# Will this change to a Trainium2 kernel pass its check?

The kernel runs 3 model parts in a row (gptneo, yuan, nllbd) on the 8 cores of one Trainium2 chip. It is written with Tile and Bass and kept as a source tree under src/, which a build step joins into one file. The check builds it, runs it in the instruction-level simulator with the race detector on, and compares the outputs with a reference. The source before the change passes.

## The change

~~~diff
--- a/src/nllbd/load.py
+++ b/src/nllbd/load.py
@@ -14,7 +14,7 @@
     out = [(k.at["mem"][:, :, :], k.ins["nllbd_mem"][:, :].rearrange("(p a) c -> p a c", a=3), None)]
     return out + [(k.at[n][:, :, :], tiles(k, n), None) for n in ("w_ck", "w_cv")]
 def loads(k):
-    out = [(k.at["w_att"][:, i, :, :], tiles(k, n), ("sc_pe", 2)) for i, n in enumerate(("w_q", "w_k", "w_v", "w_cq"))]
+    out = [(k.at["w_att"][:, i, :, :], tiles(k, n), ("got_mix", 16)) for i, n in enumerate(("w_q", "w_k", "w_v", "w_cq"))]
     for u, n, gate in ((0, "w_o", "got_y1"), (1, "w_co", "got_mix3")):
         src = k.ins[f"nllbd_{n}"][:, :].rearrange("(t p) n -> p t n", p=128)
         out += [(k.at["w_out"][:, u, t : t + 2, :], src[:, t : t + 2, :], (gate, 16)) for t in (0, 2, 4, 6)]
--- a/src/schedule.py
+++ b/src/schedule.py
@@ -20,7 +20,9 @@
     stream.batch(k, "small", load.small(k), k.act)
     stream.feed(k, 0, load.up(k) + load.down(k) + nllbd_load.memory(k))
     stream.feed(k, yuan.W_LOADS, yuan_load.projections(k), ahead=2)
-    stream.feed(k, yuan.KEY_LOADS, yuan_load.keys(k) + yuan_load.values(k))
+    keys_values = yuan_load.keys(k) + yuan_load.values(k)
+    stream.feed(k, yuan.KEY_LOADS, keys_values[:4], ahead=2)
+    stream.feed(k, yuan.KEY_LOADS + 4, keys_values[4:])
     stream.feed(k, nllbd.ATT_LOADS, nllbd_load.loads(k))
     consts.make(k)
     norm.emit(k)
@@ -65,7 +67,6 @@
     )
     merge.emit(k, 0, at["mixes3"], "got_mix3", [x])
     nllbd_norm.emit(k, 1, banks, [("merge_pe", 1), ("merge_pe", 2)])
-    merge.split(k)
     nllbd_project.cross(k)
     k.pe.wait_ge(sem["proj_act"], 3)
     vc = [at["vc"][:, j * 128 : j * 128 + 128] for j in range(3)]
@@ -73,6 +74,7 @@
         k, 1, at["qct"][:, :], at["kct"][:, :], vc, nllbd_vectors.own(k, "b_cv"), at["mixtc"][:, :], at["mixesc"][:, :, :],
         "got_mixc",
     )
+    merge.split(k)
     k.pe.wait_ge(sem["split"], 2)
     merge.emit(k, 1, at["mixesc"], "got_mixc", [at["x2hi"], at["x2lo"]])
     nllbd_norm.emit(k, 2, banks, [("merge_pe", 3), ("merge_pe", 4)])
--- a/src/yuan/load.py
+++ b/src/yuan/load.py
@@ -8,7 +8,7 @@
     return out
 def keys(k):
     past = blocks(k.ins["yuan_k_past"])
-    return [(k.at["kv"][:, n : n + 2, :], past[:, n : n + 2, :], None if n else ("got_y0t", 16)) for n in range(0, 32, 2)]
+    return [(k.at["kv"][:, n : n + 2, :], past[:, n : n + 2, :], ("got_y0t", 16) if n == 8 else None) for n in range(0, 32, 2)]
 def values(k):
     past = blocks(k.ins["yuan_v_past"])
     return [(k.at["kv"][:, n : n + 2, :], past[:, n : n + 2, :], ("kt_pe", n + 2)) for n in range(0, 32, 2)]
~~~

## Review

The diff moves merge.split in src/schedule.py, splits the KEY_LOADS feed with ahead=2, and moves the got_y0t gate in src/yuan/load.py. From the hunks at lines 20 and 65 of src/schedule.py, in which order is each engine's code emitted around both places?

~~~text
$ cat -n src/schedule.py | sed -n '1,80p'
1	from src.common import bias, consts, exchange, pe, stream
2	from src.gptneo import down, finish, load, norm, up
3	from src.nllbd import attend, memory, merge, mlp, project as nllbd_project
4	from src.nllbd import config as nllbd
5	from src.nllbd import finish as nllbd_finish
6	from src.nllbd import load as nllbd_load
7	from src.nllbd import norm as nllbd_norm
8	from src.nllbd import vectors as nllbd_vectors
9	from src.yuan import keys, output, project, rotate, scores, soft, values, vectors
10	from src.yuan import config as yuan
11	from src.yuan import load as yuan_load
12	def store(k):
13	    flat = [k.at[f"y{i}_all"][:, :, :].rearrange("p a c -> p (a c)") for i in range(3)]
14	    for f in range(4):
15	        k.act.dma_start(k.outs[0][f::4, :], flat[0][32 * f : 32 * f + 32, :])
16	    k.sp.dma_start(k.outs[2][:, :], flat[2])
17	    k.sp.dma_start(k.outs[1][:, :], flat[1])
18	def gptneo_layer(k):
19	    stream.batch(k, "rows", load.rows(k), k.act)
20	    stream.batch(k, "small", load.small(k), k.act)
21	    stream.feed(k, 0, load.up(k) + load.down(k) + nllbd_load.memory(k))
22	    stream.feed(k, yuan.W_LOADS, yuan_load.projections(k), ahead=2)
23	    stream.feed(k, yuan.KEY_LOADS, yuan_load.keys(k) + yuan_load.values(k))
24	    stream.feed(k, nllbd.ATT_LOADS, nllbd_load.loads(k))
25	    consts.make(k)
26	    norm.emit(k)
27	    stream.batch(k, "cos", yuan_load.small(k), k.pool)
28	    stream.batch(k, "small3", nllbd_load.small(k), k.pool)
29	    consts.later(k)
30	    up.emit(k)
31	    down.emit(k)
32	    vectors.emit(k)
33	    nllbd_vectors.emit(k)
34	    finish.emit(k)
35	    memory.emit(k)
36	def yuan_layer(k):
37	    project.emit(k)
38	    rotate.emit(k)
39	    bias.make(k)
40	    consts.causal(k, nllbd.NEG)
41	    stream.batch(k, "w_o", yuan_load.w_o(k), k.pool)
42	    exchange.gather(k, k.at["y0_all"][:, :, :], k.at["y0"][:, :], "got_y0")
43	    for n in range(34):
44	        if n < 32:
45	            keys.emit(k, n)
46	        if n >= 2:
47	            scores.emit(k, n - 2)
48	    soft.emit(k)
49	    values.emit(k)
50	    output.emit(k)
51	def nllbd_layer(k):
52	    at, sem = k.at, k.sem
53	    x = at["y1_all"][:, 0:4, :].rearrange("p a c -> p (a c)")
54	    banks = [k.bank[4][:, :], k.bank[5][:, :]]
55	    pe.warm(k, 0, 10, at["w_o"][:, 0:2, :].rearrange("p t n -> p (t n)"))
56	    k.pe.wait_ge(sem["got_y1"], exchange.ALL)
57	    k.pe.wait_ge(sem["causal"], 2)
58	    nllbd_norm.emit(k, 0, [x[:, 0:512], x[:, 512:1024]], [("got_y1", exchange.ALL)] * 2)
59	    nllbd_project.own(k)
60	    k.pe.wait_ge(sem["proj_act"], 2)
61	    k.pe.wait_ge(sem["proj_dve"], 1)
62	    attend.emit(
63	        k, 0, at["qkt"][:, 0:128], at["qkt"][:, 128:256], [at["v3"]], nllbd_vectors.own(k, "b_v"),
64	        at["mixt3"][:, :], at["mixes3"][:, :, :], "got_mix3",
65	    )
66	    merge.emit(k, 0, at["mixes3"], "got_mix3", [x])
67	    nllbd_norm.emit(k, 1, banks, [("merge_pe", 1), ("merge_pe", 2)])
68	    merge.split(k)
69	    nllbd_project.cross(k)
70	    k.pe.wait_ge(sem["proj_act"], 3)
71	    vc = [at["vc"][:, j * 128 : j * 128 + 128] for j in range(3)]
72	    attend.emit(
73	        k, 1, at["qct"][:, :], at["kct"][:, :], vc, nllbd_vectors.own(k, "b_cv"), at["mixtc"][:, :], at["mixesc"][:, :, :],
74	        "got_mixc",
75	    )
76	    k.pe.wait_ge(sem["split"], 2)
77	    merge.emit(k, 1, at["mixesc"], "got_mixc", [at["x2hi"], at["x2lo"]])
78	    nllbd_norm.emit(k, 2, banks, [("merge_pe", 3), ("merge_pe", 4)])
79	    merge.keep(k)
80	    nllbd_finish.own_columns(k)
~~~

src/schedule.py shows all four feeds issued at lines 21 to 24, before norm.emit, and merge.split at line 68 ahead of nllbd_project.cross. The feeds at lines 22 and 23 lead to src/common/stream.py. What does ahead=2 change there, on which engine's queue do the gates wait, and how are the load semaphores indexed?

~~~text
$ cat -n src/common/stream.py | sed -n '1,40p'
1	from src.common.names import LOAD, RING
2	def feed(k, first, loads, ahead=4):
3	    for i, (dst, src, gate) in enumerate(loads, first):
4	        if gate:
5	            k.sp.wait_ge(k.sem[gate[0]], gate[1])
6	        if i >= ahead:
7	            k.sp.wait_ge(k.sem[f"ring{(i - ahead) % RING}"], LOAD * ((i - ahead) // RING + 1))
8	        k.sp.dma_start(dst, src).then_inc(k.sem[f"ring{i % RING}"], LOAD)
9	def batch(k, sem, loads, engine):
10	    for dst, src in loads:
11	        engine.dma_start(dst, src).then_inc(k.sem[sem], 16)
~~~

src/common/stream.py lines 4 to 8 put gate waits, ring waits and DMA starts in program order on k.sp; ahead=2 only tightens the ring wait. The diff names k.at["kv"] and "w_att", so placement decides. The arena file is likely in src/common; where is SBUF memory for those tiles assigned, and by which rule?

~~~text
$ cat -n src/common/arena.py | sed -n '1,60p'
1	from math import prod
2	from src.common.names import BF16, F32
3	BASE, END = 16512, 229344
4	A = BASE
5	B = A + 65536
6	D = B + 65536
7	E = D + 24576
8	LANES = (
9	    (A, 65536, (("w_up", [128, 16, 1024], BF16), ("w_down", [128, 8, 2048], BF16))),
10	    (B + 40960, 24576, (
11	        ("x", [128, 2048], BF16), ("h", [128, 2048], BF16), ("ht", [128, 16, 128], BF16),
12	        ("hidt", [128, 8, 128], BF16), ("part", [128, 8, 256], BF16), ("parts", [128, 8, 256], BF16),
13	        ("b_up", [1, 1024], BF16),
14	    )),
15	    (B + 40960, 512, (("y0sq", [128, 256], BF16),)),
16	    (A, 65536, (("kv", [128, 32, 1024], BF16),)),
17	    (B, 65536, (("kt", [128, 32, 1024], BF16),)),
18	    (B, 2048, (("gb3", [6, 1024], BF16),)),
19	    (D, 24576, (("w_qkv", [128, 3, 8, 512], BF16),)),
20	    (B + 2048, 38912, (
21	        ("mem", [128, 3, 1024], BF16), ("memt", [128, 8, 384], BF16), ("w_ck", [128, 8, 128], BF16), ("w_cv", [128, 8, 128], BF16),
22	        ("gb_rows", [32, 128], BF16), ("x_own", [128, 256], BF16),
23	    )),
24	    (D, 24576, (("pick", [8, 8, 128], BF16), ("causal", [128, 128], BF16))),
25	    (B, 65536, (
26	        ("w_att", [128, 4, 8, 128], BF16), ("w_out", [128, 2, 8, 1024], BF16), ("w_up3", [128, 8, 512], BF16),
27	        ("w_down3", [128, 4, 1024], BF16),
28	    )),
29	    (A, 65536, (
30	        ("h3", [128, 1024], BF16), ("ht3", [128, 8, 128], BF16), ("stats3", [128, 2, 6], F32), ("mv3", [128, 2], F32),
31	        ("rstd3", [128, 1], F32), ("qkt", [128, 256], BF16), ("qct", [128, 128], BF16), ("v3", [128, 128], BF16),
32	        ("p3", [128, 2, 384], BF16), ("inv3", [128, 2, 128], BF16), ("pt3", [128, 2, 384], BF16), ("shift3", [128, 2], F32),
33	        ("tot3", [128, 2], F32), ("mixt3", [128, 128], BF16), ("mixtc", [128, 128], BF16), ("x2hi", [128, 1024], BF16), ("x2lo", [128, 1024], BF16),
34	        ("x3", [128, 1024], F32), ("hidt3", [128, 512], BF16), ("part3", [128, 8, 128], BF16), ("x3_own", [128, 128], F32),
35	        ("y2", [128, 128], BF16),
36	    )),
37	    (E, 8192, (*((f"turn{i}", [128, 256], F32) for i in (1, 2, 3, 4)),)),
38	    (E, 8192, (
39	        ("p0", [128, 128], F32), ("p1", [128, 128], F32), ("pn", [128, 256], BF16), ("pt", [128, 256], BF16),
40	        ("pd", [128, 8, 256], BF16),
41	    )),
42	    (E, 8192, (("y1_all", [128, 8, 256], BF16),)),
43	    (E + 8192, 16384, (("spread", [128, 8, 1024], BF16),)),
44	    (E + 8192, 16384, (
45	        ("mixes3", [128, 8, 128], BF16), ("mixesc", [128, 8, 128], BF16), ("parts3", [128, 8, 128], BF16),
46	        ("y2_all", [128, 8, 128], BF16),
47	    )),
48	    (E + 24576, END - E - 24576, (
49	        ("ident", [128, 128], BF16), ("perm", [128, 128], BF16), ("unperm", [128, 128], BF16), ("ones", [1, 128], BF16), ("mhalf", [128, 1], F32),
50	        ("gb", [128, 32], F32), ("b_down", [1, 256], BF16),
51	        ("g_next", [1, 256], BF16), ("turns", [1, 192], BF16), ("g_next32", [128, 2], F32), ("stats", [128, 4, 6], F32), ("mv", [128, 2], F32),
52	        ("rstd", [128, 1], F32), ("y0", [128, 256], BF16),
53	        ("msg0", [128, 129], F32), ("msgs0", [128, 8, 129], F32), ("y0_all", [128, 8, 256], BF16),
54	        ("w_o", [128, 16, 256], BF16), ("cos", [128, 128], F32), ("sin", [128, 64], F32),
55	        ("ms", [128, 1], F32), ("rs", [128, 1], F32), ("q16", [128, 256], BF16), ("v16", [128, 256], BF16),
56	        ("s_new", [128, 2], F32), ("p_new", [128, 2], F32), ("shift", [128, 2], F32), ("sum", [128, 2], F32), ("tot", [128, 2], F32),
57	        ("own8", [128, 8], F32), ("rsq", [128, 1], F32), ("diag0", [128, 128], BF16), ("diag1", [128, 128], BF16),
58	        ("mixt", [128, 256], BF16), ("mixes", [128, 8, 256], BF16), ("y1", [128, 256], BF16),
59	        ("gb3f", [128, 6, 8], F32), ("own3t", [128, 7], F32), ("up3t", [128, 4], F32),
60	        ("kct", [128, 384], BF16), ("vc", [128, 384], BF16), ("own3", [7, 128], BF16), ("wide3", [2, 1024], BF16), ("up3", [4, 128], BF16),
~~~

The arena puts kv over w_up and w_down at A (lines 9, 16), 2048 bytes per block, so kv blocks 0 to 7, the four loads now ungated, lie on w_up 0 to 7; w_att lies on kt at B (lines 17, 26). From the src/yuan/load.py hunk, which gates precede the key loads on k.sp?

~~~text
$ cat -n src/yuan/load.py | sed -n '1,30p'
1	def blocks(past):
2	    return past[:, :, :, :].rearrange("(g f) h (p r) e -> (f h p) g (r e)", f=4, r=8)
3	def projections(k):
4	    out = []
5	    for c, n in enumerate("qkv"):
6	        src = k.ins[f"yuan_w_{n}"][:, :].rearrange("(r p i) n -> p r (i n)", p=128, i=2)
7	        out += [(k.at["w_qkv"][:, c, r : r + 4, :], src[:, r : r + 4, :], None) for r in (0, 4)]
8	    return out
9	def keys(k):
10	    past = blocks(k.ins["yuan_k_past"])
11	    return [(k.at["kv"][:, n : n + 2, :], past[:, n : n + 2, :], None if n else ("got_y0t", 16)) for n in range(0, 32, 2)]
12	def values(k):
13	    past = blocks(k.ins["yuan_v_past"])
14	    return [(k.at["kv"][:, n : n + 2, :], past[:, n : n + 2, :], ("kt_pe", n + 2)) for n in range(0, 32, 2)]
15	def small(k):
16	    cos, sin = k.ins["yuan_cos"][0:1, :], k.ins["yuan_sin"][0:1, :]
17	    return [(k.at["turns"][:, 64 * i : 64 * i + 64], src) for i, src in enumerate((cos, cos, sin))]
18	def w_o(k):
19	    src = k.ins["yuan_w_o"][:, :].rearrange("(t p) n -> p t n", p=128)
20	    return [(k.at["w_o"][:, t : t + 4, :], src[:, t : t + 4, :]) for t in (0, 4, 8, 12)]
~~~

From the names got_y0t, got_mix, sc_pe, kt_pe and ring in the diff and stream.py, who increments and who waits on each of them across src?

~~~text
$ grep -rnE 'got_y0t|got_mix\b|"sc_pe|kt_pe|up_pe|"ring|ring\{|RING|ALL =|LOAD =|_LOADS|"split"|"w_up"' src
src/gptneo/down.py:2:from src.common.names import ACT, LOAD, RING
src/gptneo/down.py:7:        i = config.DOWN_LOADS + j
src/gptneo/down.py:8:        k.pe.wait_ge(sem[f"ring{i % RING}"], LOAD * (i // RING + 1))
src/gptneo/norm.py:6:    k.dve.wait_ge(sem["ring0"], LOAD)
src/gptneo/config.py:5:X_LOADS = 0
src/gptneo/config.py:6:UP_LOADS = 1
src/gptneo/config.py:7:DOWN_LOADS = 9
src/gptneo/config.py:8:END_LOADS = 17
src/gptneo/up.py:1:from src.common.names import ACT, LOAD, RING
src/gptneo/up.py:7:        i = config.UP_LOADS + t // 2
src/gptneo/up.py:8:        k.pe.wait_ge(sem[f"ring{i % RING}"], LOAD * (i // RING + 1))
src/gptneo/up.py:16:                at["w_up"][:, t, j * 128 : j * 128 + 128], at["ht"][:, t, :],
src/gptneo/up.py:27:            mm.then_inc(sem["up_pe"], 1)
src/gptneo/up.py:29:        k.act.wait_ge(sem["up_pe"], half + 1)
src/gptneo/finish.py:33:    exchange.gather(k, at["msgs0"][:, :, :], at["msg0"][:, :], "got_y0t")
src/gptneo/load.py:3:SMALL = 4
src/gptneo/load.py:7:    return out + [(k.at["w_up"][:, t : t + 2, :], w[:, t : t + 2, :], None) for t in range(0, 16, 2)]
src/nllbd/config.py:1:from src.gptneo.config import END_LOADS as MEM_LOADS
src/nllbd/config.py:2:from src.yuan.config import LAST_LOADS
src/nllbd/config.py:6:ATT_LOADS = LAST_LOADS
src/nllbd/config.py:7:O_LOADS = LAST_LOADS + 4, LAST_LOADS + 8
src/nllbd/config.py:8:UP_LOADS = LAST_LOADS + 12
src/nllbd/config.py:9:DOWN_LOADS = LAST_LOADS + 14
src/nllbd/config.py:15:    **{f"nllbd_{n}": (None, EIGHT) for n in ("w_q", "w_k", "w_v", "w_cq", "w_ck", "w_cv", "w_up")},
src/nllbd/mlp.py:2:from src.common.names import ACT, LOAD, OP, RING
src/nllbd/mlp.py:6:    for i in range(config.UP_LOADS, config.UP_LOADS + 4):
src/nllbd/mlp.py:7:        k.pe.wait_ge(sem[f"ring{i % RING}"], LOAD * (i // RING + 1))
src/nllbd/project.py:1:from src.common.names import ACT, LOAD, OP, RING
src/nllbd/project.py:5:    for i in range(config.ATT_LOADS, config.ATT_LOADS + 4):
src/nllbd/project.py:6:        k.pe.wait_ge(sem[f"ring{i % RING}"], LOAD * (i // RING + 1))
src/nllbd/merge.py:2:from src.common.names import ACT, LOAD, OP, RING
src/nllbd/merge.py:14:            i = config.O_LOADS[u] + t // 2
src/nllbd/merge.py:16:                k.pe.wait_ge(sem[f"ring{i % RING}"], LOAD * (i // RING + 1))
src/nllbd/merge.py:25:        k.dve.tensor_tensor(at["x2lo"][:, cols], k.bank[4 + n][:, :], at["x2hi"][:, cols], OP.subtract).then_inc(sem["split"], 1)
src/nllbd/memory.py:2:from src.common.names import ACT, LOAD, RING
src/nllbd/memory.py:6:    for i in range(config.MEM_LOADS, config.MEM_LOADS + 3):
src/nllbd/memory.py:7:        k.pe.wait_ge(sem[f"ring{i % RING}"], LOAD * (i // RING + 1))
src/nllbd/load.py:10:SMALL = 16
src/nllbd/load.py:17:    out = [(k.at["w_att"][:, i, :, :], tiles(k, n), ("sc_pe", 2)) for i, n in enumerate(("w_q", "w_k", "w_v", "w_cq"))]
src/nllbd/load.py:21:    up, down = tiles(k, "w_up"), k.ins["nllbd_w_down"][:, :].rearrange("(t p) n -> p t n", p=128)
(83 lines in all)
~~~

yuan/load.py lines 7 and 11 show no gate on projections, while got_y0t stood before all key loads; the grep shows up.py line 16 reading w_up, but it was truncated, so other semaphores' lists remain incomplete. Following that w_up line: in src/gptneo/up.py, in what order does the PE read w_up blocks, and what is the last reader of blocks 0 to 7?

~~~text
$ cat -n src/gptneo/up.py | sed -n '1,45p'
1	from src.common.names import ACT, LOAD, RING
2	from src.gptneo import config
3	from src.gptneo.load import SMALL
4	def emit(k):
5	    at, sem = k.at, k.sem
6	    for t in range(16):
7	        i = config.UP_LOADS + t // 2
8	        k.pe.wait_ge(sem[f"ring{i % RING}"], LOAD * (i // RING + 1))
9	        if t // 4 % 2 == 0:
10	            k.pe.wait_ge(sem["n1_act"], t // 8 * 4 + t % 4 + 1)
11	        else:
12	            k.pe.wait_ge(sem["n1_dve"], 12 + t // 8 * 4 + t % 4 + 1)
13	        for j in range(8):
14	            k.pe.matmul(
15	                k.bank[4 + j // 4][:, j % 4 * 128 : j % 4 * 128 + 128],
16	                at["w_up"][:, t, j * 128 : j * 128 + 128], at["ht"][:, t, :],
17	                start=t == 0 and j % 4 == 0, stop=False, skip_group_check=True,
18	            )
19	    k.pe.wait_ge(sem["small"], 16 * SMALL)
20	    for j in range(8):
21	        mm = k.pe.matmul(
22	            k.bank[4 + j // 4][:, j % 4 * 128 : j % 4 * 128 + 128],
23	            at["b_up"][:, j * 128 : j * 128 + 128], at["ones"][:, :],
24	            start=False, stop=j % 4 == 3, skip_group_check=True,
25	        )
26	        if j % 4 == 3:
27	            mm.then_inc(sem["up_pe"], 1)
28	    for half in range(2):
29	        k.act.wait_ge(sem["up_pe"], half + 1)
30	        k.act.activation(
31	            at["hidt"][:, 4 * half : 4 * half + 4, :], k.bank[4 + half][:, :].rearrange("p (j n) -> p j n", j=4),
32	            ACT.Gelu_apprx_tanh,
33	        ).then_inc(sem["up_act"], 1)
~~~

up.py lines 6 to 18 read w_up t 0 to 15 on the PE; up_pe is raised at line 27, after all sixteen. Hazard one: kv 0 to 7 overwrites w_up with no PE wait. From the feed of load.up and load.down in schedule.py line 21, does any gate in src/gptneo/load.py make k.sp wait for the PE?

~~~text
$ cat -n src/gptneo/load.py | sed -n '1,25p'
1	from concourse import bass
2	from src.gptneo import config
3	SMALL = 4
4	def up(k):
5	    w = k.ins["gptneo_w_up"][:, :].rearrange("(t p) n -> p t n", p=128)
6	    out = [(k.at["x"][:, :], k.ins["gptneo_x"][:, :], None)]
7	    return out + [(k.at["w_up"][:, t : t + 2, :], w[:, t : t + 2, :], None) for t in range(0, 16, 2)]
8	def down(k):
9	    w = k.ins["gptneo_w_down"][:, :].rearrange("(t p) n -> p t n", p=128)
10	    return [(k.at["w_down"][:, j, :], w[:, j, :], None) for j in range(8)]
11	def rows(k):
12	    g, b = k.ins["gptneo_g_m"][:], k.ins["gptneo_b_m"][:]
13	    return [
14	        (k.at["gb_rows"][0:16, :], g.rearrange("(t p) -> t p", p=128)),
15	        (k.at["gb_rows"][16:32, :], b.rearrange("(t p) -> t p", p=128)),
16	    ]
17	def small(k):
18	    pid = k.act.partition_id()
19	    x = k.ins["gptneo_x"][:, bass.ds(pid * config.COLS, config.COLS)]
20	    return [
21	        (k.at["b_up"][:, :], k.ins["gptneo_b_up"][:].unsqueeze(0)),
22	        (k.at["b_down"][:, :], k.ins["gptneo_b_down"][:].unsqueeze(0)),
23	        (k.at["g_next"][:, :], k.ins["yuan_g_a"][:].unsqueeze(0)),
24	        (k.at["x_own"][:, :], x),
25	    ]
~~~

src/gptneo/load.py lines 6 to 10 give x, w_up and w_down loads a None gate, so none makes k.sp wait for the PE. From schedule.py line 21 the same feed also carries nllbd_load.memory. Do the gates in src/nllbd/load.py contain any PE semaphore before the keys, and what follows on k.sp after the w_att gate?

~~~text
$ cat -n src/nllbd/load.py | sed -n '1,30p'
1	from src.nllbd import config
2	def small(k):
3	    vec = lambda n: k.ins[f"nllbd_{n}"][:]
4	    out = []
5	    for u, n in enumerate(config.NORMS):
6	        out += [(k.at["gb3"][2 * u + i : 2 * u + i + 1, :], vec(f"{c}_{n}").unsqueeze(0)) for i, c in enumerate("gb")]
7	    out += [(k.at["own3"][i : i + 1, :], vec(n).unsqueeze(0)) for i, n in enumerate(config.OWN)]
8	    out += [(k.at["wide3"][i : i + 1, :], vec(n).unsqueeze(0)) for i, n in enumerate(config.WIDE)]
9	    return out + [(k.at["up3"][:, :], vec("b_up").rearrange("(j n) -> j n", n=128))]
10	SMALL = 16
11	def tiles(k, n, t=8):
12	    return k.ins[f"nllbd_{n}"][:, :].rearrange("(p t) n -> p t n", t=t)
13	def memory(k):
14	    out = [(k.at["mem"][:, :, :], k.ins["nllbd_mem"][:, :].rearrange("(p a) c -> p a c", a=3), None)]
15	    return out + [(k.at[n][:, :, :], tiles(k, n), None) for n in ("w_ck", "w_cv")]
16	def loads(k):
17	    out = [(k.at["w_att"][:, i, :, :], tiles(k, n), ("sc_pe", 2)) for i, n in enumerate(("w_q", "w_k", "w_v", "w_cq"))]
18	    for u, n, gate in ((0, "w_o", "got_y1"), (1, "w_co", "got_mix3")):
19	        src = k.ins[f"nllbd_{n}"][:, :].rearrange("(t p) n -> p t n", p=128)
20	        out += [(k.at["w_out"][:, u, t : t + 2, :], src[:, t : t + 2, :], (gate, 16)) for t in (0, 2, 4, 6)]
21	    up, down = tiles(k, "w_up"), k.ins["nllbd_w_down"][:, :].rearrange("(t p) n -> p t n", p=128)
22	    out += [(k.at["w_up3"][:, t : t + 4, :], up[:, t : t + 4, :], None) for t in (0, 4)]
23	    return out + [(k.at["w_down3"][:, t : t + 2, :], down[:, t : t + 2, :], None) for t in (0, 2)]
~~~

nllbd/load.py lines 14 and 15 gate mem, w_ck and w_cv with None, so no PE semaphore precedes the keys; after w_att come w_out loads gated by got_y1 and got_mix3. Remaining are all k.sp users, the raisers of ring, and got_mix and sc_pe from the diff: where does each stand?

~~~text
$ grep -rnE '\.sp\b|nc\.sync|then_inc\(.*ring|"got_mix"|"sc_pe"|all_engine_barrier|\("kv"|LANES' src
src/nllbd/load.py:17:    out = [(k.at["w_att"][:, i, :, :], tiles(k, n), ("sc_pe", 2)) for i, n in enumerate(("w_q", "w_k", "w_v", "w_cq"))]
src/schedule.py:16:    k.sp.dma_start(k.outs[2][:, :], flat[2])
src/schedule.py:17:    k.sp.dma_start(k.outs[1][:, :], flat[1])
src/schedule.py:90:        k.sp.wait_ge(k.sem["got_y0"], exchange.ALL)
src/schedule.py:91:        k.sp.wait_ge(k.sem["got_y1"], exchange.ALL)
src/schedule.py:92:        k.sp.wait_ge(k.sem["got_y2"], exchange.ALL)
src/schedule.py:94:            k.sp.clobber_nop([k.sp.lower_ap(k.at[name][:, :, :])])
src/common/kit.py:7:        self.pool, self.sp = tc.nc.gpsimd, tc.nc.sync
src/common/arena.py:8:LANES = (
src/common/arena.py:16:    (A, 65536, (("kv", [128, 32, 1024], BF16),)),
src/common/arena.py:65:    for base, room, tensors in LANES:
src/common/stream.py:5:            k.sp.wait_ge(k.sem[gate[0]], gate[1])
src/common/stream.py:7:            k.sp.wait_ge(k.sem[f"ring{(i - ahead) % RING}"], LOAD * ((i - ahead) // RING + 1))
src/common/stream.py:8:        k.sp.dma_start(dst, src).then_inc(k.sem[f"ring{i % RING}"], LOAD)
src/common/names.py:12:    "sc_pe", "soft_dve", "soft_act", "pv_pe", "mix_act", "w_o", "o_pe", "o_act",
src/common/names.py:13:    "got_mix", "got_y1",
src/yuan/soft.py:11:        k.dve.wait_ge(sem["sc_pe"], h + 1)
src/yuan/output.py:6:    exchange.gather(k, at["mixes"][:, :, :], at["mixt"][:, :], "got_mix")
src/yuan/output.py:11:    k.pe.wait_ge(sem["got_mix"], exchange.ALL)
src/yuan/scores.py:17:            mm.then_inc(sem["sc_pe"], 1)
~~~

The grep shows ring raised in stream.py line 8 only, and k.sp otherwise used in schedule.py lines 16 to 17 and 90 to 94. got_mix is raised through exchange.gather at output.py line 6, and line 11 waits for exchange.ALL. From that call in src/common/exchange.py: is got_mix 16 the full exchange.ALL?

~~~text
$ cat -n src/common/exchange.py | sed -n '1,40p'
1	ALL = 16
2	SENT = 16
3	def gather(k, out, src, sem):
4	    k.pool.remote_dma_broadcast_einops(out, src, k.sem[sem], k.sem["sent"], repeat="R p c -> S p R c")
5	def scatter(k, out, src, sem):
6	    k.pool.remote_dma_broadcast_einops(out, src, k.sem[sem], k.sem["sent"], rearrange="R p S c -> S p R c")
~~~

exchange.py line 1 sets ALL = 16, so got_mix 16 in the diff equals output.py's full wait. The second hazard is the move of merge.split past attend.emit(1); the earlier grep placed split in merge.py line 25, reading bank[4 + n]. In src/nllbd/merge.py, which banks and semaphores do emit and split use, on which engines?

~~~text
$ cat -n src/nllbd/merge.py | sed -n '1,45p'
1	from src.common import bias, exchange, pe
2	from src.common.names import ACT, LOAD, OP, RING
3	from src.nllbd import config
4	HALVES = slice(0, 512), slice(512, 1024)
5	def emit(k, u, mixes, arrived, x):
6	    at, sem = k.at, k.sem
7	    for n, cols in enumerate(HALVES):
8	        pairs = [bias.along_columns(k, at["wide3"], u, cols)] + [(at["ident"][:, :], part[:, cols]) for part in x]
9	        pe.chain(k, k.bank[4 + n][:, :], pairs, stop=False)
10	    pe.warm(k, 0, 8 - 2 * u, at["w_o"][:, 0:2, :].rearrange("p t n -> p (t n)"))
11	    k.pe.wait_ge(sem[arrived], exchange.ALL)
12	    for n, cols in enumerate(HALVES):
13	        for t in range(8):
14	            i = config.O_LOADS[u] + t // 2
15	            if n == 0 and t % 2 == 0:
16	                k.pe.wait_ge(sem[f"ring{i % RING}"], LOAD * (i // RING + 1))
17	            mm = pe.chain(k, k.bank[4 + n][:, :], [(mixes[:, t, :], at["w_out"][:, u, t, cols])], start=False, stop=t == 7)
18	        mm.then_inc(sem["merge_pe"], 1)
19	def split(k):
20	    at, sem = k.at, k.sem
21	    for n, cols in enumerate(HALVES):
22	        k.act.wait_ge(sem["merge_pe"], n + 1)
23	        k.act.activation(at["x2hi"][:, cols], k.bank[4 + n][:, :], ACT.Copy).then_inc(sem["split_act"], 1)
24	        k.dve.wait_ge(sem["split_act"], n + 1)
25	        k.dve.tensor_tensor(at["x2lo"][:, cols], k.bank[4 + n][:, :], at["x2hi"][:, cols], OP.subtract).then_inc(sem["split"], 1)
26	def keep(k):
27	    for n, cols in enumerate(HALVES):
28	        k.act.wait_ge(k.sem["merge_pe"], n + 3)
29	        k.act.activation(k.at["x3"][:, cols], k.bank[4 + n][:, :], ACT.Copy).then_inc(k.sem["keep"], 1)
~~~

merge.py lines 19 to 25 read banks 4 and 5 on ACT and DVE; lines 7 to 9 overwrite them on the PE after the split wait at schedule.py line 76. The moved split now stands behind cross and attend.emit(1). From those calls, which lines in src/nllbd could write banks 4 or 5 or wait for split?

~~~text
$ grep -rnE 'bank\[|split|pe\.warm|^def |x2hi|x2lo' src/nllbd
src/nllbd/norm.py:6:def emit(k, u, halves, ready):
src/nllbd/norm.py:24:def wait_tile(k, u, t):
src/nllbd/mlp.py:4:def up(k):
src/nllbd/mlp.py:12:                k.bank[j % 2][:, j // 2 * 128 : j // 2 * 128 + 128], at["w_up3"][:, t, j * 128 : j * 128 + 128],
src/nllbd/mlp.py:18:        out, pre = at["hidt3"][:, j * 128 : j * 128 + 128], k.bank[j % 2][:, j // 2 * 128 : j // 2 * 128 + 128]
src/nllbd/mlp.py:26:def down(k):
src/nllbd/mlp.py:33:            mm = pe.chain(k, k.bank[2 + n][:, :], [pair], start=t == 0, stop=t == 3)
src/nllbd/mlp.py:37:    k.act.activation(part[:, 0:512], k.bank[2][:, :], ACT.Copy).then_inc(sem["mlp_act"], 1)
src/nllbd/mlp.py:39:    k.dve.tensor_copy(part[:, 512:1024], k.bank[3][:, :]).then_inc(sem["mlp_dve"], 1)
src/nllbd/project.py:3:def own(k):
src/nllbd/project.py:11:            mm = k.pe.matmul(k.bank[c][:, 0:128], lhst, rhs, start=n == 0, stop=n == 7)
src/nllbd/project.py:16:        at["qkt"][:, 0:128], k.bank[0][:, 0:128], ACT.Identity, bias=vectors.own(k, "b_q"), scale=config.SCALE
src/nllbd/project.py:20:        at["qkt"][:, 128:256], k.bank[1][:, 0:128], vectors.own(k, "b_k"), None, op0=OP.add
src/nllbd/project.py:23:    k.act.activation(at["v3"][:, :], k.bank[2][:, 0:128], ACT.Copy).then_inc(sem["proj_act"], 1)
src/nllbd/project.py:24:def cross(k):
src/nllbd/project.py:28:        mm = k.pe.matmul(k.bank[0][:, 0:128], at["w_att"][:, 3, t, :], at["ht3"][:, t, :], start=n == 0, stop=n == 7)
src/nllbd/project.py:32:        at["qct"][:, :], k.bank[0][:, 0:128], ACT.Identity, bias=vectors.own(k, "b_cq"), scale=config.SCALE
src/nllbd/merge.py:5:def emit(k, u, mixes, arrived, x):
src/nllbd/merge.py:9:        pe.chain(k, k.bank[4 + n][:, :], pairs, stop=False)
src/nllbd/merge.py:10:    pe.warm(k, 0, 8 - 2 * u, at["w_o"][:, 0:2, :].rearrange("p t n -> p (t n)"))
src/nllbd/merge.py:17:            mm = pe.chain(k, k.bank[4 + n][:, :], [(mixes[:, t, :], at["w_out"][:, u, t, cols])], start=False, stop=t == 7)
src/nllbd/merge.py:19:def split(k):
src/nllbd/merge.py:23:        k.act.activation(at["x2hi"][:, cols], k.bank[4 + n][:, :], ACT.Copy).then_inc(sem["split_act"], 1)
src/nllbd/merge.py:24:        k.dve.wait_ge(sem["split_act"], n + 1)
src/nllbd/merge.py:25:        k.dve.tensor_tensor(at["x2lo"][:, cols], k.bank[4 + n][:, :], at["x2hi"][:, cols], OP.subtract).then_inc(sem["split"], 1)
src/nllbd/merge.py:26:def keep(k):
src/nllbd/merge.py:29:        k.act.activation(k.at["x3"][:, cols], k.bank[4 + n][:, :], ACT.Copy).then_inc(k.sem["keep"], 1)
src/nllbd/vectors.py:6:def emit(k):
src/nllbd/vectors.py:7:    at, sem, bank = k.at, k.sem, k.bank[3]
src/nllbd/vectors.py:11:        vectors.columns(k, bank[:, 6 * t : 6 * t + 6], at["gb3"], 8, t)
src/nllbd/vectors.py:12:    vectors.columns(k, bank[:, 48:55], at["own3"], 1, 0)
src/nllbd/vectors.py:13:    vectors.columns(k, bank[:, 56:60], at["up3"], 1, 0).then_inc(sem["vec_pe"], 1)
src/nllbd/vectors.py:15:    k.dve.tensor_copy(at["gb3f"][:, :, :], bank[:, 0:48].rearrange("p (t u) -> p u t", u=6)).then_inc(sem["vec_dve"], 1)
src/nllbd/vectors.py:16:    k.dve.tensor_copy(at["up3t"][:, :], bank[:, 56:60]).then_inc(sem["vec_dve"], 1)
src/nllbd/vectors.py:17:    k.dve.tensor_copy(at["own3t"][:, :], bank[:, 48:55]).then_inc(sem["vec_dve"], 1)
src/nllbd/vectors.py:23:def own(k, name):
src/nllbd/memory.py:4:def emit(k):
src/nllbd/memory.py:23:    keys = k.bank[7][:, 0:384]
src/nllbd/memory.py:27:        mm = pe.chain(k, k.bank[6][:, a * 128 : a * 128 + 128], pairs)
src/nllbd/memory.py:32:    k.dve.tensor_copy(at["vc"][:, :], k.bank[6][:, 0:384]).then_inc(sem["mem_dve"], 1)
(56 lines in all)
~~~

The last grep shows cross using bank 0 (project.py line 28), while the list stopped at 40 of 56 lines and showed no line of src/nllbd/attend.py; attend.emit(1)'s banks stay open. The kv overwrite of w_up has both sides read: no PE wait stands before it on k.sp. Does the race detector report this pair?

## Verdict

1. The change lets kv blocks 0 to 7 load without got_y0t (new gate at n == 8), gates w_att with got_mix and moves merge.split behind attend.emit(1).
2. arena.py lines 9 and 16 place w_up and kv at A, with 2048 bytes per block in both. Thus kv 0 to 7 covers w_up 0 to 7, which the PE reads in up.py lines 14 to 18.
3. Before, got_y0t 16 stood ahead of the first key load on k.sp (yuan/load.py line 11). Now the earlier loads have gate None: x, w_up, w_down (gptneo/load.py lines 6 to 10), mem, w_ck, w_cv (nllbd/load.py lines 14 and 15), projections (yuan/load.py line 7). The ring waits concern loads alone, since stream.py line 8 raises ring. ahead=2 therefore adds no PE order; up_pe (up.py line 27) is not waited for on k.sp.
4. w_att: got_mix 16 equals exchange.ALL (exchange.py line 1), so the full mix exchange precedes it; soft.py line 11 waits for sc_pe. The links between soft and the exchange were not read, so this is likely safe.
5. merge.split: banks 4 and 5 are rewritten after the split wait (schedule.py line 76); cross uses bank 0. attend.emit(1)'s banks were not shown, so this stays open, with less weight.
6. Point 3 weighs most: the DMA write and PE reads of w_up are unordered, a data race even if the loads arrive late in time.

Forecast: data race.

## The check

~~~text
tile_stack_gptneo_yuan_nllbd.py: 39 modules, 1056 lines
E   concourse.bass_interp.WorkerRaceCondition: Worker process crashed during simulation: 1 (exit code 1), 2 (exit code 1), 3 (exit code 1), 4 (exit code 1), 5 (exit code 1), 6 (exit code 1), 7 (exit code 1), 8 (exit code 1)
E   Worker 1 raised bass_rust.RaceCondition: Single-core race (core 0)
E   WRITE(timed_kernel/kv_104) without proper synchronization with prior op READ(timed_kernel/w_up_94) which is PE instruction #18, but this WRITE is only synchronized with PE instructions through #0. The current op is SDMA packets on HWDGE queue of SP (qSPDynamicHW) engines 0,1,2,3,4,5,6,7,8,9,10,11,12,13,14,15 (#26 on engine 0).
E   Prior Instruction I-481 :  PE Matmult wait:S[n1_act]>=1 out=[dt.float32@bank4_set:[[512, 128], [1, 128]]] in=[dt.bfloat16@timed_kernel/ht_98_set:[[2048, 128], [1, 128]], dt.bfloat16@timed_kernel/w_up_94_set:[[16384, 128], [1, 128]]] start_tensor_calc=True stop_tensor_calc=False tile_size=(128, 128) tile_position=(0, 0)  layer=timed_kernel
E   Current Instruction I-260 :  SP DMACopy wait:S[ring0]>=64 out=[dt.bfloat16@timed_kernel/kv_104_set:[[32768, 128], [1024, 2], [1, 1024]]] in=[dt.bfloat16@yuan_k_past_set:[[1024, 128], [131072, 2], [1, 1024]]] queue=qSPDynamicHW mode=Copy oob_is_err=True cce_op=AluOpType.bypass single_packet=False ant_dge_precooked=True  update:S[ring2]+=16 layer=timed_kernel
E   Prior READ AP: PhysicalAccessPattern(ap=[[16384, 128], [1, 128]], offset=0, dtype=dt.bfloat16, dynamic_ap_info=None, memref='timed_kernel/w_up_94', memsetref='timed_kernel/w_up_94_set', shape_register=None, bass_ap=None)
E   Current WRITE AP: PhysicalAccessPattern(ap=[[32768, 128], [1024, 2], [1, 1024]], offset=0, dtype=dt.bfloat16, dynamic_ap_info=None, memref='timed_kernel/kv_104', memsetref='timed_kernel/kv_104_set', shape_register=None, bass_ap=None)
E   Shadow view of prior READ:98
E   Shadow view of current WRITE:9
E   Prior Instruction Traceback:
E     File "test_sim_stack_gptneo_yuan_nllbd.py", line 1161, in test_tile_stack_gptneo_yuan_nllbd
E       _rtest()
E     File "test_sim_stack_gptneo_yuan_nllbd.py", line 867, in test_tile_stack_gptneo_yuan_nllbd
E       _ret = tile_stack_gptneo_yuan_nllbd_kernel(tc, ins, outs)
E     File "src/main.py:13, in tile_stack_gptneo_yuan_nllbd_kernel
E       schedule__run(k)
E     File "src/schedule.py:88, in schedule__run
E       schedule__gptneo_layer(k)
E     File "src/schedule.py:32, in schedule__gptneo_layer
E       gptneo_up__emit(k)
E     File "src/gptneo/up.py:14, in gptneo_up__emit
E       k.pe.matmul(
E   Current Instruction Traceback:
E     File "test_sim_stack_gptneo_yuan_nllbd.py", line 1161, in test_tile_stack_gptneo_yuan_nllbd
E       _rtest()
E     File "test_sim_stack_gptneo_yuan_nllbd.py", line 867, in test_tile_stack_gptneo_yuan_nllbd
E       _ret = tile_stack_gptneo_yuan_nllbd_kernel(tc, ins, outs)
E     File "src/main.py:13, in tile_stack_gptneo_yuan_nllbd_kernel
E       schedule__run(k)
E     File "src/schedule.py:88, in schedule__run
E       schedule__gptneo_layer(k)
E     File "src/schedule.py:24, in schedule__gptneo_layer
E       common_stream__feed(k, yuan_config__KEY_LOADS, keys_values[:4], ahead=2)
E     File "src/common/stream.py:8, in common_stream__feed
E       k.sp.dma_start(dst, src).then_inc(k.sem[f"ring{i % common_names__RING}"], common_names__LOAD)
E   caused by RuntimeError: in instruction I-260: OpDebugInfo(OpDebugInfoData { op_name: None, tensorizer_id: None, filename: Some("tile_stack_gptneo_yuan_nllbd.py"), lineno: Some(179), bass_funcname: Some("common_stream__feed"), kernel_name: Some("test_tile_stack_gptneo_yuan_nllbd:timed_kernel"), 
E   (The other workers' errors are in this exception's `raised`, and on stderr.)
1 failed
~~~

## Finding the cause

The output confirms it: kv (SP, stream.py line 8, key load) writes over w_up still read by a PE matmul from up.py line 14. A replacement gate needs a semaphore raised after those reads. up.py line 27 raises up_pe; who else raises, waits on or resets it anywhere in src?

~~~text
$ grep -rnE 'up_pe|sem_clear|\.clear|split_act|n1_act' src
src/gptneo/norm.py:33:                k.act.activation(out, tile, ACT.Identity, bias=bias, scale=gain).then_inc(sem["n1_act"], 1)
src/gptneo/up.py:10:            k.pe.wait_ge(sem["n1_act"], t // 8 * 4 + t % 4 + 1)
src/gptneo/up.py:27:            mm.then_inc(sem["up_pe"], 1)
src/gptneo/up.py:29:        k.act.wait_ge(sem["up_pe"], half + 1)
src/nllbd/merge.py:23:        k.act.activation(at["x2hi"][:, cols], k.bank[4 + n][:, :], ACT.Copy).then_inc(sem["split_act"], 1)
src/nllbd/merge.py:24:        k.dve.wait_ge(sem["split_act"], n + 1)
src/common/names.py:8:    "n1_dve", "n1_pe", "n1_act", "up_pe", "up_act", "down_pe", "down_act", "down_dve",
src/common/names.py:15:    "at_pe", "at_dve", "at_act", "merge_pe", "split_act", "split", "keep", "mlp_pe", "mlp_act", "mlp_dve", "own3", "fin_pe", "fin_dve",
~~~

up_pe is raised only at up.py line 27 and waited on only at up.py line 29, with no clear found in src, so it fits as a gate. Still open is the merge.split move in schedule.py: in src/nllbd/attend.py, which banks does attend.emit use, and what would ACT or DVE wait for there?

~~~text
$ cat -n src/nllbd/attend.py | sed -n '1,70p'
1	from src.common import exchange, pe, softmax
2	from src.common.names import ACT, OP
3	def emit(k, u, qt, kt, values, bias, mixt, mixes, arrived):
4	    at, sem, keys = k.at, k.sem, kt.shape[1]
5	    d, a, p0, d0, a0 = sem["at_dve"], sem["at_act"], 6 * u, 8 * u, 3 * u
6	    banks = (3, 0) if u == 0 else (3, 2)
7	    for h in range(2):
8	        rows, out = slice(64 * h, 64 * h + 64), k.bank[banks[h]][:, 0:keys]
9	        mm = pe.chain(k, out, [(qt[rows, :], kt[rows, :])], stop=u == 1, tile_position=(64 * h, 0))
10	        if u == 0:
11	            mm = pe.chain(k, out, [(at["ident"][:, :], at["causal"][:, :])], start=False)
12	        mm.then_inc(sem["at_pe"], 1)
13	    for h in range(2):
14	        shift, tot, scores = at["shift3"][:, h : h + 1], at["tot3"][:, h : h + 1], k.bank[banks[h]][:, 0:keys]
15	        k.dve.wait_ge(sem["at_pe"], p0 + h + 1)
16	        k.dve.reduce_max(shift, scores, axis=k.x_axis, negate=True).then_inc(d, 1)
17	        k.act.wait_ge(d, d0 + h + 1)
18	        softmax.exp(k, at["p3"][:, h, 0:keys], scores, shift, 1.0, tot, a)
19	    for h in range(2):
20	        tot = at["tot3"][:, h : h + 1]
21	        k.dve.wait_ge(a, a0 + h + 1)
22	        k.dve.reciprocal(tot, tot).then_inc(d, 1)
23	        k.dve.wait_ge(d, d0 + 2 * h + 3)
24	        k.dve.tensor_scalar(at["inv3"][:, h, :], at["ident"][:, :], tot, None, op0=OP.mult).then_inc(d, 1)
25	        k.pe.wait_ge(d, d0 + 2 * h + 4)
26	        for j in range(keys // 128):
27	            tile = k.bank[6 + h][:, j * 128 : j * 128 + 128]
28	            mm = k.pe.matmul(tile, at["p3"][:, h, j * 128 : j * 128 + 128], at["inv3"][:, h, :])
29	        mm.then_inc(sem["at_pe"], 1)
30	    k.act.wait_ge(sem["at_pe"], p0 + 3)
31	    k.act.activation(at["pt3"][:, 0, 0:keys], k.bank[6][:, 0:keys], ACT.Copy).then_inc(a, 1)
32	    k.dve.wait_ge(sem["at_pe"], p0 + 4)
33	    k.dve.tensor_copy(at["pt3"][:, 1, 0:keys], k.bank[7][:, 0:keys]).then_inc(d, 1)
34	    for h in range(2):
35	        if h == 0:
36	            k.pe.wait_ge(a, a0 + 3)
37	        else:
38	            k.pe.wait_ge(d, d0 + 7)
39	        pairs = [(v[:, 64 * h : 64 * h + 64], at["pt3"][:, h, j * 128 : j * 128 + 128]) for j, v in enumerate(values)]
40	        pe.chain(k, k.bank[1][64 * h : 64 * h + 64, 0:128], pairs, tile_position=(0, 64 * h)).then_inc(sem["at_pe"], 1)
41	    k.dve.wait_ge(sem["at_pe"], p0 + 6)
42	    k.dve.tensor_scalar(mixt, k.bank[1][:, 0:128], bias, None, op0=OP.add).then_inc(d, 1)
43	    k.pool.wait_ge(d, d0 + 8)
44	    exchange.gather(k, mixes, mixt, arrived)
~~~

attend.py line 6 and lines 27 and 40 give banks 3, 2, 6, 7 and 1 for u = 1; none is bank 4 or 5, and its waits name no split. That closes the bank overlap. The earlier w_up list was cut off: which lines across src read w_up or kv?

~~~text
$ grep -rnE 'at\["(w_up|kv)"\]|KEY_LOADS|RING =|LOAD =|RING, |got_y0t' src
src/gptneo/up.py:16:                at["w_up"][:, t, j * 128 : j * 128 + 128], at["ht"][:, t, :],
src/gptneo/finish.py:33:    exchange.gather(k, at["msgs0"][:, :, :], at["msg0"][:, :], "got_y0t")
src/gptneo/load.py:7:    return out + [(k.at["w_up"][:, t : t + 2, :], w[:, t : t + 2, :], None) for t in range(0, 16, 2)]
src/schedule.py:24:    stream.feed(k, yuan.KEY_LOADS, keys_values[:4], ahead=2)
src/schedule.py:25:    stream.feed(k, yuan.KEY_LOADS + 4, keys_values[4:])
src/common/names.py:4:RING, LOAD = 8, 16
src/common/names.py:10:    "got_parts", "got_y0t", "got_y0",
src/yuan/config.py:7:KEY_LOADS = FIRST + 6
src/yuan/values.py:13:                mix[:, g, :, :], at["kv"][:, g, r * 128 : r * 128 + 128], weights,
src/yuan/project.py:7:    k.dve.wait_ge(sem["got_y0t"], exchange.ALL)
src/yuan/project.py:17:    k.pe.wait_ge(sem["got_y0t"], exchange.ALL)
src/yuan/load.py:11:    return [(k.at["kv"][:, n : n + 2, :], past[:, n : n + 2, :], ("got_y0t", 16) if n == 8 else None) for n in range(0, 32, 2)]
src/yuan/load.py:14:    return [(k.at["kv"][:, n : n + 2, :], past[:, n : n + 2, :], ("kt_pe", n + 2)) for n in range(0, 32, 2)]
src/yuan/keys.py:5:    at, sem, i, bank = k.at, k.sem, config.KEY_LOADS + n // 2, 4 + n % 4
src/yuan/keys.py:12:    tiles = [at["kv"][:, n, r * 128 : r * 128 + 128] for r in range(8)]
~~~

The grep shows up.py line 16 as the sole w_up matmul read and n == 8 as the only gated key load in yuan/load.py line 11. The patch makes the first key load wait for up_pe 2 and leaves the later gate as changed. Does the check find the early kv writes ordered now?

The message names SP instruction I-260, the first key load into kv, as a write unordered with the PE matmul I-481 that reads w_up. Both tiles start at A (src/common/arena.py lines 9 and 16), and kv blocks 0 to 7 cover w_up blocks 0 to 7. The loads ahead of it on k.sp carry gate None, and ring counts are raised by DMA loads alone (src/common/stream.py line 8), so nothing makes SP wait for the matmuls of src/gptneo/up.py lines 14 to 18. The old got_y0t gate at n = 0 did so; the change moved it to n == 8 in src/yuan/load.py line 11. up_pe reaches 2 at up.py line 27 after all sixteen w_up blocks have been read on the PE.

~~~diff
--- a/src/yuan/load.py
+++ b/src/yuan/load.py
@@ -8,7 +8,8 @@
     return out
 def keys(k):
     past = blocks(k.ins["yuan_k_past"])
-    return [(k.at["kv"][:, n : n + 2, :], past[:, n : n + 2, :], ("got_y0t", 16) if n == 8 else None) for n in range(0, 32, 2)]
+    gates = {0: ("up_pe", 2), 8: ("got_y0t", 16)}
+    return [(k.at["kv"][:, n : n + 2, :], past[:, n : n + 2, :], gates.get(n)) for n in range(0, 32, 2)]
 def values(k):
     past = blocks(k.ins["yuan_v_past"])
     return [(k.at["kv"][:, n : n + 2, :], past[:, n : n + 2, :], ("kt_pe", n + 2)) for n in range(0, 32, 2)]
~~~

The check likely passes: SP waits for up_pe 2 before kv blocks 0 to 7 and for got_y0t 16 before the rest.

~~~text
tile_stack_gptneo_yuan_nllbd.py: 39 modules, 1057 lines
Relative error of output 0 in the simulator: 2.730e-03
Relative error of output 1 in the simulator: 3.980e-03
Relative error of output 2 in the simulator: 6.561e-03
1 passed
~~~

## Why

In src/common/arena.py, kv and w_up both start at A, so kv blocks 0 to 7 lie on w_up blocks 0 to 7. The change moved the got_y0t wait in src/yuan/load.py from the first key load to n == 8, and the loads ahead of the keys on k.sp carry no gate. The first run raised RaceCondition: the SP write to kv was not synchronized with a PE matmul reading w_up from src/gptneo/up.py. Adding a wait for up_pe 2 at n = 0 made the check pass, with the w_att gate and the moved merge.split still in place.

In these versions, the first kv load over w_up held when SP first waited for got_y0t 16 or up_pe 2, and failed when only ring counts, raised by loads, stood before it.

Read before the verdict: src/schedule.py:1-80, src/common/stream.py:1-40, src/common/arena.py:1-60, src/yuan/load.py:1-30, src/gptneo/up.py:1-45, src/gptneo/load.py:1-25, src/nllbd/load.py:1-30, src/common/exchange.py:1-40, src/nllbd/merge.py:1-45.
